# Will this change to a Trainium2 kernel pass its check?

The kernel runs 3 model parts in a row (gte, moonl, ernie) on the 8 cores of one Trainium2 chip. It is written with Tile and Bass and kept as a source tree under src/, which a build step joins into one file. The check builds it, runs it in the instruction-level simulator with the race detector on, and compares the outputs with a reference. The source before the change passes.

## The change

~~~diff
--- a/src/common/exchange.py
+++ b/src/common/exchange.py
@@ -2,7 +2,8 @@
 ARMS = 128
 SENT = 16
 FIRST_BITS = {1: 16, 2: 16, 3: 16, 4: 8, 5: 8, 6: 8, 7: 8}
-FIRST_GOT = sum(FIRST_BITS.values())
+FIRST_GOT_BY_DIE = [sum(n for r, n in FIRST_BITS.items() if r // 4 == d) for d in range(2)]
+FIRST_GOT = sum(FIRST_GOT_BY_DIE)
 GOT = 16
 def to_all(k, dst, src, arrived, sent, kind, pattern, **sizes):
     k.nc.gpsimd.remote_dma_broadcast_einops(dst, src, remote_sem=arrived, local_sem=sent, sizes=sizes or None, **{kind: pattern})
@@ -25,13 +26,16 @@
     first = PhysicalAddress.from_phys(logical_to_physical_core_id(arm.logical - arm.logical % 8))
     return first, get_dma_mask_from_physical(arm.pa.phys, first.phys)
 def to_first(k, slots, src, arrived):
+    pair = arrived if isinstance(arrived, tuple) else (arrived,)
+    gains = FIRST_GOT_BY_DIE if len(pair) > 1 else [FIRST_GOT]
     for arm in k.nc.gpsimd.switch_core_id(n=ARMS):
         r = arm.logical % 8
         if r:
             first, mask = route_to_first(arm)
             assert mask.bit_count() == FIRST_BITS[r], (arm.logical, mask)
-            k.nc.gpsimd.remote_dma(slots[r], src, remote_sem=arrived, local_sem=k.s.sent, pid=first.pnc, routing_id=first.rid, dma_engine_mask=mask)
-            k.nc.gpsimd.sem_inc(arrived, FIRST_GOT)
+            k.nc.gpsimd.remote_dma(slots[r], src, remote_sem=pair[r // 4 % len(pair)], local_sem=k.s.sent, pid=first.pnc, routing_id=first.rid, dma_engine_mask=mask)
+            for sem, n in zip(pair, gains):
+                k.nc.gpsimd.sem_inc(sem, n)
         if r == 0 or FIRST_BITS[r] < SENT:
             k.nc.gpsimd.sem_inc(k.s.sent, SENT - FIRST_BITS.get(r, 0))
 
--- a/src/common/fill.py
+++ b/src/common/fill.py
@@ -9,6 +9,8 @@
     def __call__(self, n):
         for _ in range(n):
             self.taken += next(self.steps, self) is not self
+    def beat(self, i, every):
+        self(i % every == every - 1)
     def to(self, n):
         self(n - self.taken)
     def rest(self):
--- a/src/common/sems.py
+++ b/src/common/sems.py
@@ -8,11 +8,11 @@
     "mtd", "op", "gt", "up", "ga", "hd", "dn", "pt", "su",
     "ro", "mt8", "mtp", "mtc", "lt", "la", "lx", "lz", "ltt", "rk", "rq", "qx", "lp", "kn", "ke", "qo_d", "qo_a", "ko", "rx", "y1", "y3",
     "fh", "fg", "fa", "fd", "fp", "fs", "mz",
-    "kp", "kev_a", "kev_d", "eq", "er", "erp", "es", "em", "emp", "ew", "ev", "en", "eo", "er2", "er3", "ex", "eg", "eh", "ed", "ef", "ey",
+    "kp", "kev_a", "kev_d", "ep", "er", "em", "ew", "en", "er3", "ex", "eh", "ed", "ef", "ey",
     "rwp", "rw", "rwa",
-    "hi", "xa", "xx1", "xp1_1", "xp1_2", "xp1_3", "l0", "xk", "xl", "xn", "xr", "xm", "xx2", "xp2_1", "xp2_2", "xp2_3", "l1", "xf1", "xp3_1", "xp3_2", "xp3_3", "xo", "xh", "x2A", "xf", "sent",
+    "hi", "xa", "xx1", "xp1_1", "xp1_2", "xp1_3", "l0", "xk", "xl", "xn", "xr", "xm", "xx2", "xp2_1", "xp2_2", "xp2_3", "l1", "l1b", "xf1", "xp3_1", "xp3_2", "xp3_3", "xo", "xh", "x2A", "xf", "sent",
     "s_mix", "s_x1", "s_part", "s_lat", "s_mmix", "s_h2", "s_mpart", "s_f1", "s_f2",
-    "done0", "done1", "done2",
+    "done0", "done1", "done1b", "done2",
 )
 def make(tc):
     s = SimpleNamespace(**{n: tc.alloc_semaphore(n) for n in NAMES})
--- a/src/ernie/attn.py
+++ b/src/ernie/attn.py
@@ -1,6 +1,6 @@
 from src.common.isa import ACT, ALU, AX, spread
 from src.common.stream import landed
-from src.ernie.config import COLS, NK, SCALE, SEQ, SPLIT
+from src.ernie.config import COLS, LESS, MAXIMA, MIXED, NEW_LESS, NK, SCALE, SCORES, SEQ, SPLIT, SUMS
 PARTS = ((6, 0, SPLIT), (7, SPLIT, NK - SPLIT))
 def bank(k, part):
     b, _, n = PARTS[part]
@@ -17,44 +17,46 @@
         pe.matmul(new[:, 8 * j : 8 * j + 8], e.eq6[:, 8, j : j + 1].to_broadcast([128, 128]), q, start=j == 0, stop=j == SEQ - 1)
     for part, (_, first, n) in enumerate(PARTS):
         for t in range(n):
+            k.fill(1)
             for j in range(SEQ):
                 last = pe.matmul(bank(k, part)[:, t, 8 * j : 8 * j + 8], e.kT[:, 11 * j + first + t, :], e.eq6[:, 0:8, j], start=t == 0 and j == 0, stop=t == n - 1 and j == SEQ - 1)
-        last.then_inc(s.es, 1)
+        last.then_inc(s.ep, 1)
     k.fill(6)
     pe.wait_ge(s.em, 4)
-    pe.transpose(k.bank.f32(4, 128, rows=(0, COLS)), e.m1[:], k.c.id_f[:]).then_inc(s.emp, 1)
+    pe.transpose(k.bank.f32(4, 128, rows=(0, COLS)), e.m1[:], k.c.id_f[:]).then_inc(s.ep, 1)
     k.fill(4)
     pe.wait_ge(s.em, 6)
     for part, (_, _, n) in enumerate(PARTS):
-        pe.matmul(bank(k, part), k.c.ones[:COLS, :], spread(e.dg[:], 1, n), start=False, stop=True, skip_group_check=True).then_inc(s.emp, 1)
-    pe.matmul(new, k.c.ones[:COLS, :], e.dg[:], start=False, stop=True, skip_group_check=True).then_inc(s.emp, 1)
+        pe.matmul(bank(k, part), k.c.ones[:COLS, :], spread(e.dg[:], 1, n), start=False, stop=True, skip_group_check=True).then_inc(s.ep, 1)
+    pe.matmul(new, k.c.ones[:COLS, :], e.dg[:], start=False, stop=True, skip_group_check=True).then_inc(s.ep, 1)
     k.fill(5)
     pe.wait_ge(s.ew, 2)
     for t in range(NK):
         last = pe.matmul(k.bank.f32(4, COLS), k.c.ones[:], e.pT[:, t, :], start=t == 0, stop=t == NK - 1)
-    last.then_inc(s.ev, 1)
+    last.then_inc(s.ep, 1)
     for j in range(SEQ):
+        k.fill(1)
         for t in range(NK):
             last = pe.matmul(k.bank.f32(6, COLS)[:, 8 * j : 8 * j + 8], e.vc[:, j, t, :], e.pT[:, t, 8 * j : 8 * j + 8], start=t == 0, stop=t == NK - 1)
-    last.then_inc(s.ev, 1)
-    k.fill(3)
+    last.then_inc(s.ep, 1)
+    k.fill.to(96)
 def act(k):
     act, e, s = k.nc.scalar, k.e, k.s
     for part, (_, first, n) in enumerate(PARTS):
-        act.wait_ge(s.emp, 2 + part)
+        act.wait_ge(s.ep, LESS[part])
         act.activation(e.pT[:, first : first + n, :], bank(k, part), ACT.Exp, scale=SCALE).then_inc(s.ew, 1)
-    act.wait_ge(s.emp, 4)
+    act.wait_ge(s.ep, NEW_LESS)
     act.activation(e.pn[:], k.bank.f32(5, COLS), ACT.Exp, scale=SCALE).then_inc(s.ew, 1)
 def dve(k):
     dve, e, s = k.nc.vector, k.e, k.s
     for part, dst in enumerate((e.m1, e.m2)):
-        dve.wait_ge(s.es, part + 1)
+        dve.wait_ge(s.ep, SCORES[part])
         dve.tensor_reduce(dst[:], bank(k, part).rearrange("p t c -> p c t"), axis=AX.X, op=ALU.max).then_inc(s.em, 1)
     dve.wait_ge(s.em, 1)
     dve.tensor_tensor(e.m1[:], e.m1[:], k.bank.f32(5, COLS), op=ALU.max).then_inc(s.em, 1)
     dve.wait_ge(s.em, 3)
     dve.tensor_tensor(e.m1[:], e.m1[:], e.m2[:], op=ALU.max).then_inc(s.em, 1)
-    dve.wait_ge(s.emp, 1)
+    dve.wait_ge(s.ep, MAXIMA)
     dve.tensor_reduce(e.m3[:], k.bank.f32(4, 128, rows=(0, COLS)), axis=AX.X, op=ALU.max).then_inc(s.em, 1)
     dve.wait_ge(s.em, 5)
     dve.tensor_scalar(e.dg[:], k.c.id[:COLS, :COLS], e.m3[:], -1.0, op0=ALU.mult, op1=ALU.mult).then_inc(s.em, 1)
@@ -63,11 +65,11 @@
     groups = lambda ap: ap.rearrange("p (j g) -> p j g", g=8)
     dve.wait_ge(s.ew, 3)
     dve.tensor_tensor(groups(e.pvn[:]), groups(e.pn[:]), spread(e.qk[:, 9, :], 2, 8), op=ALU.mult).then_inc(s.en, 1)
-    dve.wait_ge(s.ev, 1)
+    dve.wait_ge(s.ep, SUMS)
     dve.tensor_tensor(e.tot[:], k.bank.f32(4, COLS), e.pn[:], op=ALU.add).then_inc(s.en, 1)
     dve.wait_ge(s.en, 2)
     dve.reciprocal(e.tot[:], e.tot[:]).then_inc(s.en, 1)
-    dve.wait_ge(s.ev, 2)
+    dve.wait_ge(s.ep, MIXED)
     dve.tensor_tensor(e.pvn[:], k.bank.f32(6, COLS), e.pvn[:], op=ALU.add).then_inc(s.en, 1)
     dve.wait_ge(s.en, 4)
     dve.tensor_tensor(e.emix[:], e.pvn[:], e.tot[:], op=ALU.mult).then_inc(s.en, 1)
--- a/src/ernie/config.py
+++ b/src/ernie/config.py
@@ -4,4 +4,5 @@
 SPLIT = 6
 FT = 3
 SCALE = 0.088388348
+PROJ, SWAP, SCORES, MAXIMA, LESS, NEW_LESS, SUMS, MIXED, OUT, ROWS, TURNED, GATE, UP, DOWN, TOTAL = 1, 2, (3, 4), 5, (6, 7), 8, 9, 10, 11, 12, 13, 14, 15, 16, 17
 
--- a/src/ernie/mlp.py
+++ b/src/ernie/mlp.py
@@ -2,7 +2,7 @@
 from src.common.exchange import FIRST_GOT
 from src.common.isa import ACT, ALU
 from src.common.stream import landed
-from src.ernie.config import FT
+from src.ernie.config import DOWN, FT, GATE, TOTAL, UP
 def pe(k):
     pe, e, s = k.nc.tensor, k.e, k.s
     for name in ("ewg", "ewu", "ewd"):
@@ -13,25 +13,25 @@
         for f in range(FT):
             for t in range(8):
                 last = pe.matmul(out[:, f], w[:, t, f * 128 : f * 128 + 128], e.h2A[:, t, :], start=t == 0, stop=t == 7)
-        last.then_inc(s.eg, 1)
+        last.then_inc(s.ep, 1)
     pe.wait_ge(s.eh, 2)
     y = k.bank.f32(7, 192).rearrange("p (t n) -> p t n", t=8)
     for m in range(8):
         for f in range(FT):
             last = pe.matmul(y[:, m, :], e.ewd[:, f, m * 128 : m * 128 + 128], e.ehid[:, f, :], start=f == 0, stop=f == FT - 1)
-    last.then_inc(s.ed, 1)
+    last.then_inc(s.ep, 1)
 def act(k):
     act, e, s = k.nc.scalar, k.e, k.s
-    act.wait_ge(s.eg, 1)
+    act.wait_ge(s.ep, GATE)
     act.activation(e.eact[:], k.bank.f32(4, 72), ACT.Silu).then_inc(s.eh, 1)
-    act.wait_ge(s.ed, 1)
+    act.wait_ge(s.ep, DOWN)
     act.copy(e.epart[:], k.bank.f32(7, 192)).then_inc(s.ed, 1)
 def dve(k):
     dve, e, s = k.nc.vector, k.e, k.s
-    dve.wait_ge(s.eg, 2)
+    dve.wait_ge(s.ep, UP)
     dve.wait_ge(s.eh, 1)
     dve.tensor_tensor(e.ehid[:].rearrange("p f n -> p (f n)"), e.eact[:], k.bank.f32(5, 72), op=ALU.mult).then_inc(s.eh, 1)
-    dve.wait_ge(s.ed, 2)
+    dve.wait_ge(s.ed, 1)
     dve.tensor_copy(e.parts[:, 0, :], e.epart[:]).then_inc(s.ef, 1)
 def clear(k):
     k.nc.gpsimd.wait_ge(k.s.ko, 2)
@@ -42,7 +42,7 @@
     k.nc.gpsimd.wait_ge(k.s.ones, 7)
 def pool(k):
     e, s = k.e, k.s
-    k.nc.gpsimd.wait_ge(s.ed, 2)
+    k.nc.gpsimd.wait_ge(s.ed, 1)
     exchange.to_first(k, [e.parts[:, r, :] for r in range(8)], e.epart[:], s.xf)
 def finish_pe(k):
     pe, e, s = k.nc.tensor, k.e, k.s
@@ -50,8 +50,8 @@
     pe.wait_ge(s.xf, FIRST_GOT)
     for r in range(8):
         last = pe.matmul(k.bank.f32(6, 192), k.c.id[:], e.parts[:, r, :], start=r == 0, stop=r == 7)
-    last.then_inc(s.ey, 1)
-    pe.wait_ge(s.ey, 2)
+    last.then_inc(s.ep, 1)
+    pe.wait_ge(s.ey, 1)
     for half in range(2):
         for t in range(4):
             last = pe.transpose(k.bank.bf(4 + half, 512, rows=(0, 24))[:, t * 128 : t * 128 + 128], e.yT[:, 4 * half + t, :], k.c.id[:])
@@ -59,7 +59,7 @@
 def finish_dve(k):
     dve, e, s = k.nc.vector, k.e, k.s
     dve.wait_ge(s.x2A, FIRST_GOT)
-    dve.wait_ge(s.ey, 1)
+    dve.wait_ge(s.ep, TOTAL)
     out = e.yT[:].rearrange("p t (i r) -> p t r i", i=3)
     dve.tensor_tensor(out, k.bank.f32(6, 192).rearrange("p (t r i) -> p t r i", t=8, r=8), e.x2A[:].rearrange("p r (t i) -> p t r i", t=8), op=ALU.add).then_inc(s.ey, 1)
     dve.wait_ge(s.rwp, 4)
--- a/src/ernie/oproj.py
+++ b/src/ernie/oproj.py
@@ -4,6 +4,7 @@
 from src.common.isa import ACT, ALU, cast, spread
 from src.common.norms import act_rstd
 from src.common.stream import landed
+from src.ernie.config import OUT, ROWS, TURNED
 def out(k):
     return k.bank.f32(7, 48).rearrange("p (t n) -> p t n", t=8)
 def pe(k):
@@ -13,22 +14,22 @@
     for m in range(8):
         for g in range(8):
             last = pe.matmul(out(k)[:, m, :], e.ewo[:, g, m * 128 : m * 128 + 128], e.emix[:, g::8], start=g == 0, stop=g == 7)
-    last.then_inc(s.eo, 1)
-    k.fill(18)
+    last.then_inc(s.ep, 1)
+    k.fill(48)
     pe.wait_ge(s.nq, 6)
     for t in range(8):
         last = pe.matmul(k.bank.f32(5, 3), k.c.ones[:], e.esq2[:, t, :], start=t == 0, stop=t == 7)
     last.then_inc(s.ns, 1)
-    k.fill(6)
+    k.fill(24)
     pe.wait_ge(s.no, 7)
     for t in range(8):
         last = pe.transpose(k.bank.bf(4, 1024, rows=(0, 3))[:, t * 128 : t * 128 + 128], e.eh2[:, t, :], k.c.id[:])
-    last.then_inc(s.er2, 1)
-    k.fill.to(192)
+    last.then_inc(s.ep, 1)
+    k.fill.rest()
     pe.wait_ge(s.xh, GOT)
     for t in range(8):
         last = pe.transpose(k.bank.bf(6, 192)[:, 24 * t : 24 * t + 24], e.h2R[:, t * 128 : t * 128 + 128], k.c.id[:24, :24])
-    last.then_inc(s.er2, 1)
+    last.then_inc(s.ep, 1)
 def act(k):
     act, e, s = k.nc.scalar, k.e, k.s
     act.wait_ge(s.ex, 3)
@@ -37,7 +38,7 @@
     act_rstd(k, k.bank.f32(5, 3), 1024, k.c.eps[:, 1:2], 5, e.ers2[:])
 def dve(k):
     dve, e, s = k.nc.vector, k.e, k.s
-    dve.wait_ge(s.eo, 1)
+    dve.wait_ge(s.ep, OUT)
     dve.tensor_copy(e.xoS[:], out(k)[:, :, 3:6]).then_inc(s.ex, 1)
     dve.tensor_tensor(e.ex2[:], out(k)[:, :, 0:3], e.x6[:, 0], op=ALU.add).then_inc(s.ex, 1)
     dve.wait_ge(s.ex, 2)
@@ -51,11 +52,11 @@
     dve.tensor_tensor(e.eh2[:], e.exg2[:], spread(e.ers2[:], 1, 8), op=ALU.mult).then_inc(s.no, 1)
 def dve_rows(k):
     dve, e, s = k.nc.vector, k.e, k.s
-    dve.wait_ge(s.er2, 1)
+    dve.wait_ge(s.ep, ROWS)
     dve.tensor_copy(e.hrow[:], k.bank.bf(4, 1024, rows=(0, 3))).then_inc(s.er3, 1)
 def dve_all(k):
     dve, e, s = k.nc.vector, k.e, k.s
-    dve.wait_ge(s.er2, 2)
+    dve.wait_ge(s.ep, TURNED)
     dve.tensor_copy(e.h2A[:].rearrange("p t n -> p (t n)"), k.bank.bf(6, 192)).then_inc(s.er3, 1)
 def pool(k):
     pool, e, s = k.nc.gpsimd, k.e, k.s
--- a/src/ernie/qkv.py
+++ b/src/ernie/qkv.py
@@ -2,6 +2,7 @@
 from src.common.isa import ACT, ALU, cast, spread
 from src.common.norms import act_rstd
 from src.common.stream import landed
+from src.ernie.config import PROJ, SWAP
 def act(k):
     act, e, s = k.nc.scalar, k.e, k.s
     act.wait_ge(s.y3, 1)
@@ -23,10 +24,11 @@
         w, first = ((e.ewq, 128 * j), (e.ewk, 0), (e.ewv, 0))[max(0, j - 7)]
         for t in range(8):
             last = pe.matmul(ps[:, j], w[:, t, first : first + 128], e.eh6[:, :, t, :], start=t == 0, stop=t == 7)
-    last.then_inc(s.eq, 1)
+            k.fill.beat(t, 5)
+    last.then_inc(s.ep, 1)
     k.fill(3)
     pe.wait_ge(s.er, 1)
-    pe.matmul(k.bank.f32(5, 54), k.c.swap_f[:], e.qk[:, 0:9].rearrange("p j n -> p (j n)"), start=True, stop=True).then_inc(s.erp, 1)
+    pe.matmul(k.bank.f32(5, 54), k.c.swap_f[:], e.qk[:, 0:9].rearrange("p j n -> p (j n)"), start=True, stop=True).then_inc(s.ep, 1)
     k.fill(2)
 def dve(k):
     dve, e, s = k.nc.vector, k.e, k.s
@@ -35,11 +37,13 @@
     dve.wait_ge(s.ng, 5)
     dve.wait_ge(s.nr, 5)
     dve.tensor_tensor(e.eh6[:], e.exg[:], spread(e.ers[:].rearrange("p (s n) -> p s n", s=2), 2, 8), op=ALU.mult).then_inc(s.no, 1)
-    dve.wait_ge(s.eq, 1)
+def dve_turn(k):
+    dve, e, s = k.nc.vector, k.e, k.s
+    dve.wait_ge(s.ep, PROJ)
     dve.tensor_copy(e.qk[:].rearrange("p j n -> p (j n)"), k.bank.f32(4, 60)).then_inc(s.er, 1)
     dve.wait_ge(s.er, 1)
     dve.tensor_scalar(e.et[:], e.qk[:, 0:9], k.c.ecs[:, 0:1], None, op0=ALU.mult).then_inc(s.er, 1)
     dve.wait_ge(s.er, 2)
-    dve.wait_ge(s.erp, 1)
+    dve.wait_ge(s.ep, SWAP)
     dve.scalar_tensor_tensor(e.eq6[:].rearrange("p j n -> p (j n)"), k.bank.f32(5, 54), k.c.ecs[:, 1:2], e.et[:].rearrange("p j n -> p (j n)"), op0=ALU.mult, op1=ALU.add).then_inc(s.er, 1)
 
--- a/src/moonl/first.py
+++ b/src/moonl/first.py
@@ -45,6 +45,7 @@
     for f in range(len(HIDDEN)):
         for i in range(8):
             last = pe.matmul(out[:, i], m.mwd[:, f, i * 128 : i * 128 + 128], m.fhid[:, f, :], start=f == 0 and i == 0, stop=f == len(HIDDEN) - 1 and i == 7)
+        k.fill(1)
     last.then_inc(s.fd, 1)
     k.fill(24)
 def act(k):
--- a/src/moonl/plan.py
+++ b/src/moonl/plan.py
@@ -1,6 +1,6 @@
 from src.common.arena import ACTS, ACTS_END, END, KB, LAND, LAND_END, W1, W2, W3, stack
 from src.common.isa import BF, F32, P
-KEEP = stack(LAND + 16 * KB, LAND_END, ("land1", (64, 8, 1024), BF), ("latA", (P, 8, 2, 64), BF), ("krA", (96, 8, 64), BF), ("qA", (96, 8, 128), BF))
+KEEP = stack(LAND + 16 * KB, LAND_END, ("land1", (64, 4, 1024), BF), ("land1b", (64, 4, 1024), BF), ("latA", (P, 8, 2, 64), BF), ("krA", (96, 8, 64), BF), ("qA", (96, 8, 128), BF))
 MLP = {**stack(W1, W2, ("mwd", (P, 6, 1024), BF)), **stack(W2, W3, ("mwg", (P, 8, 704), BF), ("mwu", (P, 8, 704), BF))}
 OUT = stack(W3 + 34 * KB, END, ("mwo", (P, 8, 1024), BF))
 IN = stack(W3, W3 + 34 * KB, ("wq9", (P, 9, 12, 128), BF), ("wkv", (P, 8, 288), BF), ("lift", (P, 2, 2, 128), BF), ("tab", (64, 2, 16), BF), ("tab8", (64, 2, 8, 16), BF))
--- a/src/moonl/rows.py
+++ b/src/moonl/rows.py
@@ -1,4 +1,7 @@
 from src.common import exchange
+from src.common.exchange import FIRST_GOT_BY_DIE
+def landing(k, r):
+    return (k.m.land1, k.m.land1b)[r // 4][:, r % 4, :]
 def half(k, x):
     return k.bank.bf(2 + x, 512, rows=(0, 64))
 def pe(k):
@@ -19,9 +22,15 @@
     dve, m, s = k.nc.vector, k.m, k.s
     dve.wait_ge(s.rw, 3)
     dve.wait_ge(s.rwa, 1)
-    dve.tensor_copy(m.land1[:, 0, :], m.mrows[:]).then_inc(s.rw, 1)
+    dve.tensor_copy(landing(k, 0), m.mrows[:]).then_inc(s.rw, 1)
 def pool(k):
     k.nc.gpsimd.wait_ge(k.s.rw, 3)
     k.nc.gpsimd.wait_ge(k.s.rwa, 1)
-    exchange.to_first(k, [k.m.land1[:, r, :] for r in range(8)], k.m.mrows[:], k.s.l1)
+    exchange.to_first(k, [landing(k, r) for r in range(8)], k.m.mrows[:], (k.s.l1, k.s.l1b))
+def pool_done(k):
+    pool, s = k.nc.gpsimd, k.s
+    pool.wait_ge(s.rw, 4)
+    for arrived, n, done in ((s.l1, FIRST_GOT_BY_DIE[0], s.done1), (s.l1b, FIRST_GOT_BY_DIE[1], s.done1b)):
+        pool.wait_ge(arrived, n)
+        pool.sem_inc(done, 1)
 
--- a/src/schedule.py
+++ b/src/schedule.py
@@ -38,9 +38,8 @@
     items += [gate(s.s_lat, 4 * SENT), gate(s.mz, 1)] + m_loads.down_w(k) + e_loads.key_value_w(k)
     items += [gate(s.kev_a, 8), gate(s.kev_d, 9)] + e_loads.queries(k)
     items += [gate(s.s_mmix, SENT)] + values
-    out = e_loads.out_w(k)
-    items += [gate(s.s_f1, 3 * SENT), gate(s.s_h2, 3 * SENT)] + out[:2]
-    items += [gate(s.s_f2, 4 * SENT)] + out[2:] + e_loads.gate_w(k) + e_loads.down_w(k) + e_loads.up_w(k)
+    items += [gate(s.s_f2, 4 * SENT)] + e_loads.out_w(k)
+    items += e_loads.gate_w(k) + e_loads.up_w(k) + e_loads.down_w(k)
     return items
 def sp(k):
     nc, s = k.nc, k.s
@@ -78,13 +77,10 @@
     m_oproj.pool(k)
     m_first.pool(k)
     e_oproj.pool(k)
-    m_mlp.pool(k, (0, 1))
+    m_mlp.pool(k, (0, 1, 2))
     e_mlp.pool(k)
-    m_mlp.pool(k, (2,))
     m_rows.pool(k)
-    nc.gpsimd.wait_ge(s.rw, 4)
-    nc.gpsimd.wait_ge(s.l1, FIRST_GOT)
-    nc.gpsimd.sem_inc(s.done1, 1)
+    m_rows.pool_done(k)
     for sem, sends in ((s.s_mpart, 3), (s.s_f1, 3), (s.s_f2, 4), (s.sent, 7)):
         nc.gpsimd.wait_ge(sem, sends * SENT)
 def pe(k):
@@ -117,7 +113,6 @@
     e_attn.pe(k)
     e_oproj.pe(k)
     e_mlp.pe(k)
-    k.fill.rest()
     m_rows.pe(k)
     e_mlp.finish_pe(k)
 def act(k):
@@ -139,12 +134,10 @@
     e_qkv.act(k)
     m_mlp.act_up(k, (0,))
     e_attn.act(k)
-    m_mlp.act_up(k, (1,))
+    m_mlp.act_up(k, (1, 2))
     e_oproj.act(k)
-    m_mlp.act_up(k, (2,), back=False)
-    m_mlp.act_parts(k, (0, 1))
+    m_mlp.act_parts(k, (0, 1, 2))
     e_mlp.act(k)
-    m_mlp.act_parts(k, (2,))
     m_rows.act(k)
     e_mlp.finish_act(k)
 def dve(k):
@@ -164,13 +157,13 @@
     m_oproj.dve(k)
     m_first.dve(k)
     e_qkv.dve(k)
+    m_mlp.dve_up(k, (0,))
+    e_qkv.dve_turn(k)
     e_attn.dve(k)
-    m_mlp.dve_up(k, (0,))
     e_attn.dve_mix(k)
+    m_mlp.dve_up(k, (1, 2))
     e_oproj.dve(k)
-    m_mlp.dve_up(k, (1,))
     e_oproj.dve_rows(k)
-    m_mlp.dve_up(k, (2,))
     e_oproj.dve_all(k)
     e_mlp.dve(k)
     m_mlp.dve_sum(k, (0, 1, 2))
@@ -185,15 +178,18 @@
     s = k.s
     k.ga, k.ma = g_attn.describe(k), m_attn.describe(k)
     placed = [t[:] for part in (k.c, k.g, k.m, k.e) for t in vars(part).values()] + [k.bank.all[:]]
-    rows = {s.done0: k.g.land0[:], s.done1: k.m.land1[:]}
+    rows = {s.done0: k.g.land0[:], s.done1: k.m.land1[:], s.done1b: k.m.land1b[:]}
     done = {(sem, 1): [t] for sem, t in rows.items()} | {(s.done2, 2): [t for t in placed if all(t.tensor.name != r.tensor.name for r in rows.values())]}
     with tc.tile_critical(name="layers", done=done):
         for program in (sp, pool, pe, act, dve):
             program(k)
     out = outs[0][:, :].rearrange("(j r) d -> j r d", r=8)
+    out1 = outs[1][:, :].rearrange("(i r) d -> i r d", r=8)
     with tc.If(k.pid == 0):
-        nc.sync.dma_start(out[16:80], k.g.land0[0:64])
-        nc.sync.dma_start(out[0:16], k.g.land0[64:80])
-        nc.sync.dma_start(outs[1][:, :].rearrange("(i r) d -> i r d", r=8), k.m.land1[:])
+        for r in range(8):
+            nc.sync.dma_start(out[16:80, r], k.g.land0[0:64, r])
+            nc.sync.dma_start(out[0:16, r], k.g.land0[64:80, r])
+        for r in range(8):
+            nc.sync.dma_start(out1[:, r], m_rows.landing(k, r))
     nc.scalar.dma_start(outs[2][:, :], k.e.erows[:])
 
~~~

## Review

The change alters semaphores, the SP load order, fill counts and the remote landing rows. What order do SP and Pool follow in src/schedule.py before the change?

~~~text
$ cat -n src/schedule.py | sed -n '1,80p'
1	from types import SimpleNamespace
2	from src.common import arena, attention, consts, params, sems, stream
3	from src.common import exchange, fill, warm
4	from src.common.exchange import FIRST_GOT, SENT
5	from src.ernie import attn as e_attn
6	from src.ernie import keys as e_keys
7	from src.ernie import loads as e_loads
8	from src.ernie import mlp as e_mlp
9	from src.ernie import oproj as e_oproj
10	from src.ernie import plan as e_plan
11	from src.ernie import qkv as e_qkv
12	from src.gte import attn as g_attn
13	from src.gte import loads as g_loads
14	from src.gte import mlp as g_mlp
15	from src.gte import oproj as g_oproj
16	from src.gte import plan as g_plan
17	from src.gte import qkv as g_qkv
18	from src.gte import rows as g_rows
19	from src.gte import turn as g_turn
20	from src.moonl import attn as m_attn
21	from src.moonl import first as m_first
22	from src.moonl import inp as m_inp
23	from src.moonl import lift as m_lift
24	from src.moonl import loads as m_loads
25	from src.moonl import mlp as m_mlp
26	from src.moonl import oproj as m_oproj
27	from src.moonl import plan as m_plan
28	from src.moonl import proj as m_proj
29	from src.moonl import reorder as m_reorder
30	from src.moonl import rows as m_rows
31	def loads(k):
32	    s, gate = k.s, stream.gate
33	    values = e_loads.values(k)
34	    items = g_loads.own(k) + g_loads.up_w(k) + g_loads.down_w(k) + m_loads.queries(k)
35	    items += [gate(s.s_mix, 2 * SENT)] + m_loads.latent(k)
36	    items += [gate(s.s_x1, 3 * SENT)] + m_loads.out_w(k) + m_loads.gate_up_w(k)
37	    items += [gate(s.s_part, 3 * SENT), gate(s.dn, 4)] + e_loads.keys(k)
38	    items += [gate(s.s_lat, 4 * SENT), gate(s.mz, 1)] + m_loads.down_w(k) + e_loads.key_value_w(k)
39	    items += [gate(s.kev_a, 8), gate(s.kev_d, 9)] + e_loads.queries(k)
40	    items += [gate(s.s_mmix, SENT)] + values
41	    out = e_loads.out_w(k)
42	    items += [gate(s.s_f1, 3 * SENT), gate(s.s_h2, 3 * SENT)] + out[:2]
43	    items += [gate(s.s_f2, 4 * SENT)] + out[2:] + e_loads.gate_w(k) + e_loads.down_w(k) + e_loads.up_w(k)
44	    return items
45	def sp(k):
46	    nc, s = k.nc, k.s
47	    first = g_loads.inputs(k) + g_loads.out_w(k) + g_loads.gate_w(k)
48	    stream.issue(k, first, window=sems.RING)
49	    k.pid = nc.sync.partition_id()
50	    rest = loads(k)
51	    k.at = stream.places(first + rest)
52	    stream.issue(k, rest, len(first))
53	    nc.sync.wait_ge(s.rw, 2)
54	    nc.sync.wait_ge(s.l0, FIRST_GOT)
55	    nc.sync.nop().then_inc(s.done0, 1)
56	def pool(k):
57	    nc, s = k.nc, k.s
58	    consts.pool(k)
59	    g_qkv.pool_fill(k)
60	    g_qkv.pool(k, k.g.wkh, k.g.wk, "wk")
61	    g_turn.pool(k)
62	    g_qkv.pool(k, k.g.wqh, k.g.wq, "wq")
63	    exchange.hello(k)
64	    consts.pool_loads(k)
65	    attention.pool(k, k.ga)
66	    g_attn.pool(k)
67	    g_oproj.pool(k)
68	    m_reorder.pool(k)
69	    m_first.pool_clear(k)
70	    g_mlp.pool(k)
71	    m_inp.pool(k)
72	    m_proj.pool(k)
73	    m_lift.pool(k)
74	    g_rows.pool(k)
75	    attention.pool(k, k.ma)
76	    e_mlp.clear(k)
77	    m_attn.pool(k)
78	    m_oproj.pool(k)
79	    m_first.pool(k)
80	    e_oproj.pool(k)
~~~

Lines 31 to 44 of src/schedule.py give the load order, with gates on s_f1 and s_h2 (3*SENT) before the first two out_w items, which the change replaces by one gate on s_f2. What orders do the pool, PE, activation and vector programs follow from line 80 on?

~~~text
$ cat -n src/schedule.py | sed -n '80,159p'
80	    e_oproj.pool(k)
81	    m_mlp.pool(k, (0, 1))
82	    e_mlp.pool(k)
83	    m_mlp.pool(k, (2,))
84	    m_rows.pool(k)
85	    nc.gpsimd.wait_ge(s.rw, 4)
86	    nc.gpsimd.wait_ge(s.l1, FIRST_GOT)
87	    nc.gpsimd.sem_inc(s.done1, 1)
88	    for sem, sends in ((s.s_mpart, 3), (s.s_f1, 3), (s.s_f2, 4), (s.sent, 7)):
89	        nc.gpsimd.wait_ge(sem, sends * SENT)
90	def pe(k):
91	    k.pid_pe = k.nc.tensor.partition_id()
92	    k.nc.tensor.wait_ge(k.s.ones, 1)
93	    warm.keep(k, 6, 7)
94	    g_turn.pe(k, (0, 1, 2))
95	    g_turn.pe_biases(k)
96	    g_qkv.pe(k, 0)
97	    g_turn.pe(k, (3, 4))
98	    g_turn.pe_tables(k)
99	    g_qkv.pe(k, 1)
100	    g_qkv.pe(k, 2)
101	    g_qkv.pe_values(k)
102	    g_attn.pe(k, k.ga)
103	    g_turn.pe_own(k)
104	    params.pe(k)
105	    g_oproj.pe(k)
106	    g_mlp.pe(k)
107	    m_inp.pe(k)
108	    m_proj.pe(k)
109	    g_rows.pe(k)
110	    e_keys.pe(k)
111	    m_lift.pe(k)
112	    m_attn.pe(k, k.ma)
113	    m_oproj.pe(k)
114	    k.fill.give(m_mlp.steps(k))
115	    m_first.pe(k)
116	    e_qkv.pe(k)
117	    e_attn.pe(k)
118	    e_oproj.pe(k)
119	    e_mlp.pe(k)
120	    k.fill.rest()
121	    m_rows.pe(k)
122	    e_mlp.finish_pe(k)
123	def act(k):
124	    consts.act_loads(k)
125	    k.nc.scalar.preload_act_table_set("natural_log_exp_and_others")
126	    g_turn.act(k)
127	    g_qkv.act(k)
128	    attention.act(k, k.ga)
129	    g_turn.act_own(k)
130	    g_oproj.act(k)
131	    g_mlp.act(k)
132	    m_inp.act(k)
133	    m_proj.act(k)
134	    e_keys.act(k)
135	    m_lift.act(k)
136	    attention.act(k, k.ma)
137	    m_oproj.act(k)
138	    m_first.act(k)
139	    e_qkv.act(k)
140	    m_mlp.act_up(k, (0,))
141	    e_attn.act(k)
142	    m_mlp.act_up(k, (1,))
143	    e_oproj.act(k)
144	    m_mlp.act_up(k, (2,), back=False)
145	    m_mlp.act_parts(k, (0, 1))
146	    e_mlp.act(k)
147	    m_mlp.act_parts(k, (2,))
148	    m_rows.act(k)
149	    e_mlp.finish_act(k)
150	def dve(k):
151	    k.pid_dve = k.nc.vector.partition_id()
152	    g_turn.dve(k)
153	    g_qkv.dve(k)
154	    attention.dve(k, k.ga)
155	    params.dve(k)
156	    g_oproj.dve(k)
157	    g_mlp.dve(k)
158	    m_inp.dve(k)
159	    m_proj.dve(k)
~~~

The filler work is m_mlp.steps, so what are its steps and waits?

~~~text
$ cat -n src/moonl/mlp.py | sed -n '1,80p'
1	from src.common import exchange, mlp, norms
2	from src.common.exchange import GOT
3	from src.common.isa import ALU
4	from src.moonl.config import CFG
5	G0, D0, P0 = 6, 4, 3
6	def steps(k):
7	    pe, m, s = k.nc.tensor, k.m, k.s
8	    pe.wait_ge(s.no, 5)
9	    pe.wait_ge(s.xx2, 3 * GOT)
10	    for g in range(len(CFG.GROUPS)):
11	        yield from mlp.up_steps(k, CFG, m.h2[:], m.mwg, m.mwu, g, G0)
12	    yield from mlp.down_steps(k, CFG, m.mhid, m.mwd, G0)
13	def act_up(k, groups, back=True):
14	    k.nc.scalar.preload_act_table(CFG.FUNC)
15	    for g in groups:
16	        mlp.up_act(k, CFG, k.m.mact, g, G0)
17	    if back:
18	        k.nc.scalar.preload_act_table_set(norms.TABLES)
19	def act_parts(k, runs):
20	    for j in runs:
21	        mlp.part_act(k, CFG, k.m.mpart, j, D0)
22	def dve_up(k, groups):
23	    for g in groups:
24	        mlp.up_dve(k, CFG, k.m.mact, k.m.mhid, g, G0)
25	def dve_sum(k, runs):
26	    m, s = k.m, k.s
27	    mlp.sum_dve(k, CFG, m.x2[:].rearrange("p t n -> p (t n)"), m.mrecv, m.mu[:], (s.xp2_1, s.xp2_2, s.xp2_3), 3, runs)
28	def dve_last(k):
29	    dve, m, s = k.nc.vector, k.m, k.s
30	    dve.wait_ge(s.su, 6)
31	    dve.wait_ge(s.dn, D0 + 4)
32	    dve.tensor_tensor(m.y1T[:].rearrange("p t n -> p (t n)"), mlp.out(k, CFG, 0), m.mu[:], op=ALU.add).then_inc(s.y1, 1)
33	def pool(k, runs):
34	    m, s = k.m, k.s
35	    for j in runs:
36	        x = CFG.ORDER[j]
37	        k.nc.gpsimd.wait_ge(s.pt, P0 + j + 1)
38	        exchange.to_die(k, [(x, m.mrecv[:, x - 1], m.mpart[:, x - 1], (s.xp2_1, s.xp2_2, s.xp2_3)[x - 1])], s.s_mpart)
~~~

The schedule lines show e_attn.pe and e_attn.act beside the filler. What are the waits and banks of src/ernie/attn.py before the change?

~~~text
$ cat -n src/ernie/attn.py | sed -n '1,80p'
1	from src.common.isa import ACT, ALU, AX, spread
2	from src.common.stream import landed
3	from src.ernie.config import COLS, NK, SCALE, SEQ, SPLIT
4	PARTS = ((6, 0, SPLIT), (7, SPLIT, NK - SPLIT))
5	def bank(k, part):
6	    b, _, n = PARTS[part]
7	    return k.bank.f32(b, COLS * n).rearrange("p (t c) -> p t c", c=COLS)
8	def pe(k):
9	    pe, e, s = k.nc.tensor, k.e, k.s
10	    landed(k, pe, "vc")
11	    pe.wait_ge(s.er, 3)
12	    pe.wait_ge(s.kev_d, 9)
13	    pe.wait_ge(s.kev_a, 8)
14	    new = k.bank.f32(5, COLS)
15	    for j in range(SEQ):
16	        q = e.eq6[:, 0:8, j]
17	        pe.matmul(new[:, 8 * j : 8 * j + 8], e.eq6[:, 8, j : j + 1].to_broadcast([128, 128]), q, start=j == 0, stop=j == SEQ - 1)
18	    for part, (_, first, n) in enumerate(PARTS):
19	        for t in range(n):
20	            for j in range(SEQ):
21	                last = pe.matmul(bank(k, part)[:, t, 8 * j : 8 * j + 8], e.kT[:, 11 * j + first + t, :], e.eq6[:, 0:8, j], start=t == 0 and j == 0, stop=t == n - 1 and j == SEQ - 1)
22	        last.then_inc(s.es, 1)
23	    k.fill(6)
24	    pe.wait_ge(s.em, 4)
25	    pe.transpose(k.bank.f32(4, 128, rows=(0, COLS)), e.m1[:], k.c.id_f[:]).then_inc(s.emp, 1)
26	    k.fill(4)
27	    pe.wait_ge(s.em, 6)
28	    for part, (_, _, n) in enumerate(PARTS):
29	        pe.matmul(bank(k, part), k.c.ones[:COLS, :], spread(e.dg[:], 1, n), start=False, stop=True, skip_group_check=True).then_inc(s.emp, 1)
30	    pe.matmul(new, k.c.ones[:COLS, :], e.dg[:], start=False, stop=True, skip_group_check=True).then_inc(s.emp, 1)
31	    k.fill(5)
32	    pe.wait_ge(s.ew, 2)
33	    for t in range(NK):
34	        last = pe.matmul(k.bank.f32(4, COLS), k.c.ones[:], e.pT[:, t, :], start=t == 0, stop=t == NK - 1)
35	    last.then_inc(s.ev, 1)
36	    for j in range(SEQ):
37	        for t in range(NK):
38	            last = pe.matmul(k.bank.f32(6, COLS)[:, 8 * j : 8 * j + 8], e.vc[:, j, t, :], e.pT[:, t, 8 * j : 8 * j + 8], start=t == 0, stop=t == NK - 1)
39	    last.then_inc(s.ev, 1)
40	    k.fill(3)
41	def act(k):
42	    act, e, s = k.nc.scalar, k.e, k.s
43	    for part, (_, first, n) in enumerate(PARTS):
44	        act.wait_ge(s.emp, 2 + part)
45	        act.activation(e.pT[:, first : first + n, :], bank(k, part), ACT.Exp, scale=SCALE).then_inc(s.ew, 1)
46	    act.wait_ge(s.emp, 4)
47	    act.activation(e.pn[:], k.bank.f32(5, COLS), ACT.Exp, scale=SCALE).then_inc(s.ew, 1)
48	def dve(k):
49	    dve, e, s = k.nc.vector, k.e, k.s
50	    for part, dst in enumerate((e.m1, e.m2)):
51	        dve.wait_ge(s.es, part + 1)
52	        dve.tensor_reduce(dst[:], bank(k, part).rearrange("p t c -> p c t"), axis=AX.X, op=ALU.max).then_inc(s.em, 1)
53	    dve.wait_ge(s.em, 1)
54	    dve.tensor_tensor(e.m1[:], e.m1[:], k.bank.f32(5, COLS), op=ALU.max).then_inc(s.em, 1)
55	    dve.wait_ge(s.em, 3)
56	    dve.tensor_tensor(e.m1[:], e.m1[:], e.m2[:], op=ALU.max).then_inc(s.em, 1)
57	    dve.wait_ge(s.emp, 1)
58	    dve.tensor_reduce(e.m3[:], k.bank.f32(4, 128, rows=(0, COLS)), axis=AX.X, op=ALU.max).then_inc(s.em, 1)
59	    dve.wait_ge(s.em, 5)
60	    dve.tensor_scalar(e.dg[:], k.c.id[:COLS, :COLS], e.m3[:], -1.0, op0=ALU.mult, op1=ALU.mult).then_inc(s.em, 1)
61	def dve_mix(k):
62	    dve, e, s = k.nc.vector, k.e, k.s
63	    groups = lambda ap: ap.rearrange("p (j g) -> p j g", g=8)
64	    dve.wait_ge(s.ew, 3)
65	    dve.tensor_tensor(groups(e.pvn[:]), groups(e.pn[:]), spread(e.qk[:, 9, :], 2, 8), op=ALU.mult).then_inc(s.en, 1)
66	    dve.wait_ge(s.ev, 1)
67	    dve.tensor_tensor(e.tot[:], k.bank.f32(4, COLS), e.pn[:], op=ALU.add).then_inc(s.en, 1)
68	    dve.wait_ge(s.en, 2)
69	    dve.reciprocal(e.tot[:], e.tot[:]).then_inc(s.en, 1)
70	    dve.wait_ge(s.ev, 2)
71	    dve.tensor_tensor(e.pvn[:], k.bank.f32(6, COLS), e.pvn[:], op=ALU.add).then_inc(s.en, 1)
72	    dve.wait_ge(s.en, 4)
73	    dve.tensor_tensor(e.emix[:], e.pvn[:], e.tot[:], op=ALU.mult).then_inc(s.en, 1)
~~~

The lines of src/moonl/mlp.py show the filler yielding from mlp.up_steps and mlp.down_steps after waits on no and xx2. Which banks, waits and yields do those functions in src/common/mlp.py have?

~~~text
$ cat -n src/common/mlp.py | sed -n '1,80p'
1	from src.common.isa import ALU
2	SLOTS = 4
3	def bank(k, cfg, b, j):
4	    n = SLOTS * cfg.TOK
5	    return k.bank.f32(b, n, at=j * n)
6	def whole(k, cfg, b, g):
7	    return k.bank.f32(b, len(cfg.GROUPS[g]) * SLOTS * cfg.TOK)
8	def out(k, cfg, slot):
9	    return k.bank.f32(cfg.DOWN + slot, cfg.KT * cfg.TOK)
10	def up_steps(k, cfg, xp, wg, wu, g, g0):
11	    pe, s = k.nc.tensor, k.s
12	    if g >= 2:
13	        pe.wait_ge(s.hd, g0 + g - 1)
14	    for w, b, sem in ((wg, g % 2, s.gt), (wu, 2 + g % 2, s.up)):
15	        for j, f in enumerate(cfg.GROUPS[g]):
16	            first = cfg.TILES[f]
17	            dst = bank(k, cfg, b, j).rearrange("p (s n) -> p s n", s=SLOTS)
18	            for t in range(cfg.KT):
19	                last = pe.matmul(dst, w[:, t, first : first + 128], xp[:, :, t, :], start=t == 0, stop=t == cfg.KT - 1)
20	                if t == cfg.KT - 1 and f == cfg.GROUPS[g][-1]:
21	                    last.then_inc(sem, 1)
22	                yield
23	def up_act(k, cfg, buf, g, g0):
24	    act, s = k.nc.scalar, k.s
25	    src = whole(k, cfg, g % 2, g)
26	    act.wait_ge(s.gt, g0 + g + 1)
27	    if g >= 2:
28	        act.wait_ge(s.hd, g0 + g - 1)
29	    act.activation(buf[:, g % 2, : src.shape[1]], src, cfg.FUNC).then_inc(s.ga, 1)
30	def up_dve(k, cfg, buf, hid, g, g0):
31	    dve, s = k.nc.vector, k.s
32	    src, tiles = whole(k, cfg, 2 + g % 2, g), cfg.GROUPS[g]
33	    dve.wait_ge(s.up, g0 + g + 1)
34	    dve.wait_ge(s.ga, g0 + g + 1)
35	    dst = hid[:, tiles[0] : tiles[-1] + 1, :].rearrange("p m n -> p (m n)")
36	    dve.tensor_tensor(dst, buf[:, g % 2, : src.shape[1]], src, op=ALU.mult).then_inc(s.hd, 1)
37	def down_steps(k, cfg, hid, wd, g0):
38	    pe, s = k.nc.tensor, k.s
39	    for slot in cfg.ORDER:
40	        ps = out(k, cfg, slot)
41	        for g, tiles in enumerate(cfg.GROUPS):
42	            if slot == cfg.ORDER[0]:
43	                pe.wait_ge(s.hd, g0 + (max(g + 1, len(cfg.GROUPS) - 1) if cfg.DOWN < 4 else g + 1))
44	            for f in tiles:
45	                for m in range(cfg.KT):
46	                    last = pe.matmul(ps[:, m * cfg.TOK : (m + 1) * cfg.TOK], wd[:, f, m * 128 : (m + 1) * 128], hid[:, f, slot * cfg.TOK : (slot + 1) * cfg.TOK],
47	                                     start=f == 0 and m == 0, stop=f == len(cfg.TILES) - 1 and m == cfg.KT - 1)
48	                    if f == len(cfg.TILES) - 1 and m == cfg.KT - 1:
49	                        last.then_inc(s.dn, 1)
50	                    yield
51	def part_act(k, cfg, part, j, d0):
52	    act, s = k.nc.scalar, k.s
53	    x = cfg.ORDER[j]
54	    act.wait_ge(s.dn, d0 + j + 1)
55	    act.copy(part[:, x - 1], out(k, cfg, x)).then_inc(s.pt, 1)
56	def sum_dve(k, cfg, x, recv, u, arrived, u0, runs=range(SLOTS - 1)):
57	    dve, s = k.nc.vector, k.s
58	    for j in runs:
59	        slot = cfg.ORDER[j]
60	        dve.wait_ge(arrived[slot - 1], 16)
61	        if j:
62	            dve.wait_ge(s.su, u0 + j)
63	        dve.tensor_tensor(u, u if j else x, recv[:, slot - 1], op=ALU.add).then_inc(s.su, 1)
~~~

The filler's bodies in src/common/mlp.py get CFG from src/moonl/config.py. What group sizes, bank numbers, run order and function does that configuration give?

~~~text
$ grep -rnE '.*' src/moonl/config.py
1:from types import SimpleNamespace
2:from src.common.isa import ACT
3:KT, TOK = 8, 64
4:HIDDEN = [128 * f for f in range(5)] + [576]
5:GROUPS = [(0, 1), (2, 3), (4, 5)]
6:FIRST = 3
7:FUNC = ACT.Silu
8:SCALE = 0.132680694
9:BLOCKS = 4
10:CFG = SimpleNamespace(KT=KT, TOK=TOK, TILES=HIDDEN, GROUPS=GROUPS, FUNC=FUNC, DOWN=0, ORDER=(1, 3, 2, 0))
~~~

Filler counts follow: 32 steps per up group, 96 for three, 48 per down slot, and the first down step waits for hd 8, which the vector engine now gives only after dve_mix. The hazards are fills past 96 before MIXED, the SP gates s_f1 and s_h2, the act tables and the ep counts. The fill counts in src/ernie/qkv.py are part of what decides how far the filler gets before vector up group 0 and before MIXED. What fills and waits does that file have before the change?

~~~text
$ grep -rnE '.*' src/ernie/qkv.py
1:from src.common.consts import col
2:from src.common.isa import ACT, ALU, cast, spread
3:from src.common.norms import act_rstd
4:from src.common.stream import landed
5:def act(k):
6:    act, e, s = k.nc.scalar, k.e, k.s
7:    act.wait_ge(s.y3, 1)
8:    act.activation(e.esq[:], e.x6[:], ACT.Square).then_inc(s.nq, 1)
9:    act.wait_ge(s.ns, 7)
10:    act_rstd(k, k.bank.f32(7, 6), 1024, k.c.eps[:, 1:2], 4, e.ers[:])
11:def pe(k):
12:    pe, e, s = k.nc.tensor, k.e, k.s
13:    pe.wait_ge(s.nq, 5)
14:    for t in range(8):
15:        last = pe.matmul(k.bank.f32(7, 6).rearrange("p (s n) -> p s n", s=2), k.c.ones[:], e.esq[:, :, t, :], start=t == 0, stop=t == 7)
16:    last.then_inc(s.ns, 1)
17:    k.fill(6)
18:    for name in ("ewk", "ewv", "ewq"):
19:        landed(k, pe, name)
20:    pe.wait_ge(s.no, 6)
21:    ps = k.bank.f32(4, 60).rearrange("p (j s n) -> p j s n", j=10, s=2)
22:    for j in range(10):
23:        w, first = ((e.ewq, 128 * j), (e.ewk, 0), (e.ewv, 0))[max(0, j - 7)]
24:        for t in range(8):
25:            last = pe.matmul(ps[:, j], w[:, t, first : first + 128], e.eh6[:, :, t, :], start=t == 0, stop=t == 7)
26:    last.then_inc(s.eq, 1)
27:    k.fill(3)
28:    pe.wait_ge(s.er, 1)
29:    pe.matmul(k.bank.f32(5, 54), k.c.swap_f[:], e.qk[:, 0:9].rearrange("p j n -> p (j n)"), start=True, stop=True).then_inc(s.erp, 1)
30:    k.fill(2)
31:def dve(k):
32:    dve, e, s = k.nc.vector, k.e, k.s
33:    dve.wait_ge(s.y3, 1)
34:    dve.tensor_tensor(e.exg[:], e.x6[:], spread(cast(col(k, "ernie_g_a"), 3), 1, 2), op=ALU.mult).then_inc(s.ng, 1)
35:    dve.wait_ge(s.ng, 5)
36:    dve.wait_ge(s.nr, 5)
37:    dve.tensor_tensor(e.eh6[:], e.exg[:], spread(e.ers[:].rearrange("p (s n) -> p s n", s=2), 2, 8), op=ALU.mult).then_inc(s.no, 1)
38:    dve.wait_ge(s.eq, 1)
39:    dve.tensor_copy(e.qk[:].rearrange("p j n -> p (j n)"), k.bank.f32(4, 60)).then_inc(s.er, 1)
40:    dve.wait_ge(s.er, 1)
(44 lines in all)
~~~

Steps taken reach 30 after m_first.pe, 51 after e_qkv.pe and 83 before fill.to(96) if NK is 11 and SEQ 6, so no down step precedes MIXED. The SP gates were possibly the one drain of s_h2. Who uses s_h2, ep's old names and the changed counts?

~~~text
$ grep -rnE 's_h2|s_f1|s_f2|s\.(eq|erp|es|emp|ev|eo|er2|eg|ed|ey|l1|l0|done1|ep|l1b)\b|land1|FIRST_GOT\b|^(NK|SEQ|SPLIT|COLS)|fill\.' src
src/gte/mlp.py:18:        fill.run(mlp.up_steps(k, CFG, g.x1T[:], g.wg, g.wu, j, 0))
src/gte/mlp.py:19:    fill.run(mlp.down_steps(k, CFG, g.hid, g.wd, 0))
src/gte/rows.py:16:    exchange.to_first(k, [k.g.land0[:, r, :] for r in range(8)], k.g.rows[:], k.s.l0)
src/ernie/config.py:2:COLS = SEQ * GROUP
src/ernie/config.py:3:NK = 11
src/ernie/config.py:4:SPLIT = 6
src/ernie/mlp.py:2:from src.common.exchange import FIRST_GOT
src/ernie/mlp.py:16:        last.then_inc(s.eg, 1)
src/ernie/mlp.py:22:    last.then_inc(s.ed, 1)
src/ernie/mlp.py:25:    act.wait_ge(s.eg, 1)
src/ernie/mlp.py:27:    act.wait_ge(s.ed, 1)
src/ernie/mlp.py:28:    act.copy(e.epart[:], k.bank.f32(7, 192)).then_inc(s.ed, 1)
src/ernie/mlp.py:31:    dve.wait_ge(s.eg, 2)
src/ernie/mlp.py:34:    dve.wait_ge(s.ed, 2)
src/ernie/mlp.py:45:    k.nc.gpsimd.wait_ge(s.ed, 2)
src/ernie/mlp.py:50:    pe.wait_ge(s.xf, FIRST_GOT)
src/ernie/mlp.py:53:    last.then_inc(s.ey, 1)
src/ernie/mlp.py:54:    pe.wait_ge(s.ey, 2)
src/ernie/mlp.py:61:    dve.wait_ge(s.x2A, FIRST_GOT)
src/ernie/mlp.py:62:    dve.wait_ge(s.ey, 1)
src/ernie/mlp.py:64:    dve.tensor_tensor(out, k.bank.f32(6, 192).rearrange("p (t r i) -> p t r i", t=8, r=8), e.x2A[:].rearrange("p r (t i) -> p t r i", t=8), op=ALU.add).then_inc(s.ey, 1)
src/ernie/attn.py:22:        last.then_inc(s.es, 1)
src/ernie/attn.py:25:    pe.transpose(k.bank.f32(4, 128, rows=(0, COLS)), e.m1[:], k.c.id_f[:]).then_inc(s.emp, 1)
src/ernie/attn.py:29:        pe.matmul(bank(k, part), k.c.ones[:COLS, :], spread(e.dg[:], 1, n), start=False, stop=True, skip_group_check=True).then_inc(s.emp, 1)
src/ernie/attn.py:30:    pe.matmul(new, k.c.ones[:COLS, :], e.dg[:], start=False, stop=True, skip_group_check=True).then_inc(s.emp, 1)
src/ernie/attn.py:35:    last.then_inc(s.ev, 1)
src/ernie/attn.py:39:    last.then_inc(s.ev, 1)
src/ernie/attn.py:44:        act.wait_ge(s.emp, 2 + part)
src/ernie/attn.py:46:    act.wait_ge(s.emp, 4)
src/ernie/attn.py:51:        dve.wait_ge(s.es, part + 1)
src/ernie/attn.py:57:    dve.wait_ge(s.emp, 1)
src/ernie/attn.py:66:    dve.wait_ge(s.ev, 1)
src/ernie/attn.py:70:    dve.wait_ge(s.ev, 2)
src/ernie/qkv.py:26:    last.then_inc(s.eq, 1)
src/ernie/qkv.py:29:    pe.matmul(k.bank.f32(5, 54), k.c.swap_f[:], e.qk[:, 0:9].rearrange("p j n -> p (j n)"), start=True, stop=True).then_inc(s.erp, 1)
src/ernie/qkv.py:38:    dve.wait_ge(s.eq, 1)
src/ernie/qkv.py:43:    dve.wait_ge(s.erp, 1)
src/ernie/oproj.py:16:    last.then_inc(s.eo, 1)
src/ernie/oproj.py:26:    last.then_inc(s.er2, 1)
src/ernie/oproj.py:27:    k.fill.to(192)
(66 lines in all)
~~~

The list was cut at 40 of 66 lines, so it did not yet show s_h2; it gives NK 11, SPLIT 6 and no ep. In which lines of src/ do s_h2, the l1 and land1 names and the done names stand?

~~~text
$ grep -rnE 's_h2|s_f1\b|s_f2\b|s_mpart|s_mmix|s_lat\b|\bl1\b|land1|done[0-9]|s\.(er2|es|emp|ev|eg|eo|eq|erp|ed|ey)\b.*$^|SEQ =|s\.sent|dma_reset|sem_clear' src
src/ernie/config.py:1:GROUP, SEQ = 8, 6
src/ernie/mlp.py:66:    dve.tensor_copy(e.erows[:, 0:512], k.bank.bf(4, 512, rows=(0, 24))).then_inc(s.done2, 1)
src/ernie/mlp.py:70:    act.copy(e.erows[:, 512:1024], k.bank.bf(5, 512, rows=(0, 24))).then_inc(s.done2, 1)
src/ernie/oproj.py:64:    exchange.to_partner(k, e.xoR[:], e.xoS[:], s.xo, s.sent)
src/ernie/oproj.py:66:    exchange.to_all(k, e.h2R[:], e.hrow[:], s.xh, s.sent, "repeat", "R i n -> S (R i) n")
src/moonl/proj.py:70:    exchange.to_all(k, m.krA[64:96], m.krT[64:96, :], s.xk, s.s_lat, "repeat", "R p f -> S p R f")
src/moonl/proj.py:72:    exchange.to_all(k, m.latA[:].rearrange("p r t n -> p r (t n)"), m.latT[:].rearrange("p t n -> p (t n)"), s.xl, s.s_lat, "repeat", "R p f -> S p R f")
src/moonl/proj.py:74:    exchange.to_all(k, m.qA[0:64], m.qn[:], s.xn, s.s_lat, "rearrange", "R (h d) S n -> S d R (h n)", h=2)
src/moonl/proj.py:76:    exchange.to_all(k, m.qA[64:96], m.qr[:].rearrange("p x h n -> p x (h n)"), s.xr, s.s_lat, "rearrange", "R (S d) x c -> S (x d) R c", d=16)
src/moonl/first.py:27:    exchange.to_die(k, [(x, m.hF[:, SLOT.index(x)], m.hF[:, OWN], s.xf1) for x in range(1, 4)], s.s_f1)
src/moonl/first.py:77:                        (3, m.frecv[:, 2, 0], m.fpart[:, three], s.xp3_3), (3, m.frecv[:, 2, 1], m.fpart[:, two], s.xp3_3)], s.s_f2)
src/moonl/mlp.py:38:        exchange.to_die(k, [(x, m.mrecv[:, x - 1], m.mpart[:, x - 1], (s.xp2_1, s.xp2_2, s.xp2_3)[x - 1])], s.s_mpart)
src/moonl/attn.py:46:    k.nc.gpsimd.wait_ge(k.s.s_lat, 4 * SENT)
src/moonl/attn.py:48:    exchange.to_all(k, m.mixR[:], m.mix[:], k.s.xm, k.s.s_mmix, "rearrange", "R (S i) b n -> S (b i) R n", i=16)
src/moonl/rows.py:22:    dve.tensor_copy(m.land1[:, 0, :], m.mrows[:]).then_inc(s.rw, 1)
src/moonl/rows.py:26:    exchange.to_first(k, [k.m.land1[:, r, :] for r in range(8)], k.m.mrows[:], k.s.l1)
src/moonl/plan.py:3:KEEP = stack(LAND + 16 * KB, LAND_END, ("land1", (64, 8, 1024), BF), ("latA", (P, 8, 2, 64), BF), ("krA", (96, 8, 64), BF), ("qA", (96, 8, 128), BF))
src/moonl/oproj.py:51:    exchange.to_die(k, [(x, k.m.h2[:, x], k.m.h2[:, 0], k.s.xx2) for x in range(1, 4)], k.s.s_h2)
src/schedule.py:38:    items += [gate(s.s_lat, 4 * SENT), gate(s.mz, 1)] + m_loads.down_w(k) + e_loads.key_value_w(k)
src/schedule.py:40:    items += [gate(s.s_mmix, SENT)] + values
src/schedule.py:42:    items += [gate(s.s_f1, 3 * SENT), gate(s.s_h2, 3 * SENT)] + out[:2]
src/schedule.py:43:    items += [gate(s.s_f2, 4 * SENT)] + out[2:] + e_loads.gate_w(k) + e_loads.down_w(k) + e_loads.up_w(k)
src/schedule.py:55:    nc.sync.nop().then_inc(s.done0, 1)
src/schedule.py:86:    nc.gpsimd.wait_ge(s.l1, FIRST_GOT)
src/schedule.py:87:    nc.gpsimd.sem_inc(s.done1, 1)
src/schedule.py:88:    for sem, sends in ((s.s_mpart, 3), (s.s_f1, 3), (s.s_f2, 4), (s.sent, 7)):
src/schedule.py:188:    rows = {s.done0: k.g.land0[:], s.done1: k.m.land1[:]}
src/schedule.py:189:    done = {(sem, 1): [t] for sem, t in rows.items()} | {(s.done2, 2): [t for t in placed if all(t.tensor.name != r.tensor.name for r in rows.values())]}
src/schedule.py:197:        nc.sync.dma_start(outs[1][:, :].rearrange("(i r) d -> i r d", r=8), k.m.land1[:])
src/common/exchange.py:11:    to_all(k, k.c.hello[:], k.c.zero[0:16, 0:16], k.s.hi, k.s.sent, "repeat", "R p f -> S p R f")
src/common/exchange.py:33:            k.nc.gpsimd.remote_dma(slots[r], src, remote_sem=arrived, local_sem=k.s.sent, pid=first.pnc, routing_id=first.rid, dma_engine_mask=mask)
src/common/exchange.py:36:            k.nc.gpsimd.sem_inc(k.s.sent, SENT - FIRST_BITS.get(r, 0))
src/common/sems.py:13:    "hi", "xa", "xx1", "xp1_1", "xp1_2", "xp1_3", "l0", "xk", "xl", "xn", "xr", "xm", "xx2", "xp2_1", "xp2_2", "xp2_3", "l1", "xf1", "xp3_1", "xp3_2", "xp3_3", "xo", "xh", "x2A", "xf", "sent",
src/common/sems.py:14:    "s_mix", "s_x1", "s_part", "s_lat", "s_mmix", "s_h2", "s_mpart", "s_f1", "s_f2",
src/common/sems.py:15:    "done0", "done1", "done2",
~~~

Grep over src/ shows s_h2 at three places: its name at src/common/sems.py:14, the send at src/moonl/oproj.py:51 and the SP gate at src/schedule.py:42 that the diff deletes. Open: does the simulator report s_h2 left without a wait, and is a semaphore handle a tuple for to_first?

~~~text
$ grep -rnE '[Ss]emaphore[^"]*(race|not ordered|unordered|never waited|still pending|at the end|kernel end|no wait)|(race|kernel.s end|end of the kernel)[^"]*[Ss]emaphore|class \w*Sem\w*(Handle)?\b|def then_inc' lib/concourse
(library or docs, not printed)
~~~

lib/concourse/bass_primitives_rust.pyi:40 gives SemaphoreHandle as a class of its own; nothing printed says it is a tuple, so the single case of to_first likely stays. What happens at the end of a run with transfers outstanding, in lib/concourse/bass_interp.py?

~~~text
$ cat -n lib/concourse/bass_interp.py | sed -n '5462,5535p'
(library or docs, not printed)
~~~

Lines 5479 to 5492 of lib/concourse/bass_interp.py answer it: at the end of a program, where the race detector and check_outstanding_dma are on, the simulator raises if a DMA's semaphore increment was waited for by no engine of the core. Does the run end with a semaphore race on s_h2?

## Verdict

1. The change folds PE counts into ep, moves filler and vector work, splits land1 and drops two SP gates.
2. Filler: up groups take 96 steps. m_first gives 30, e_qkv 6+10+3+2=21, attention 11+6+4+5+6=32: 83, then to(96). The first down step, which waits for hd 8, follows MIXED, so up_dve(1,2) is not blocked; up_dve(0) needs 32 steps, present before PROJ. No cycle found.
3. ep: the PE order gives 1 to 17 as in config.
4. Bytes: land1 and land1b fill the old 16 KB.
5. l1 gets 3*16=48, l1b 4*8=32; Pool waits for l1 before done1 and for l1b before done1b.
6. Open: act tables for Silu in e_mlp.act, Tile's handling of the 24 output DMAs, then_inc after a fill in m_first.
7. Weighing most: grep shows s_h2 sent at src/moonl/oproj.py:51 and waited for at src/schedule.py:42 alone. The diff deletes that gate; the final Pool list at line 88 holds s_mpart, s_f1, s_f2 and sent, without s_h2. bass_interp.py:5479 raises at program end, where the race detector and check_outstanding_dma are on, for a DMA increment no engine of the core waited for. The report class was not read; semaphore race is likely.

Forecast: semaphore race.

## The check

~~~text
tile_stack_gte_moonl_ernie.py: 45 modules, 1893 lines
E   concourse.bass_interp.WorkerRaceCondition: Worker process crashed during simulation: 2 (exit code 1), 3 (exit code 1), 4 (exit code 1), 5 (exit code 1), 6 (exit code 1), 7 (exit code 1), 8 (exit code 1)
E   Worker 2 raised bass_rust.SemaphoreRace: Pool (I-9484) clears semaphore 224:s_h2 from 48 to 0 but is not ordered after these increments of it, which may then land after it:
E     Pool (I-2913) (incremented it to 16)
E     Pool (I-2914) (incremented it to 32)
E     Pool (I-2915) (incremented it to 48)
E   (The other workers' errors are in this exception's `raised`, and on stderr.)
1 failed
~~~

## Finding the cause

The run ended in SemaphoreRace: Pool clears s_h2 (224) from 48 to 0 unordered after three Pool instructions that raised it to 16, 32 and 48. The class is the one forecast; the message names a clear of s_h2. Where does the final Pool wait list now stand in the changed src/schedule.py, and which sends does it hold?

~~~text
$ cat -n src/schedule.py | sed -n '31,90p'
31	def loads(k):
32	    s, gate = k.s, stream.gate
33	    values = e_loads.values(k)
34	    items = g_loads.own(k) + g_loads.up_w(k) + g_loads.down_w(k) + m_loads.queries(k)
35	    items += [gate(s.s_mix, 2 * SENT)] + m_loads.latent(k)
36	    items += [gate(s.s_x1, 3 * SENT)] + m_loads.out_w(k) + m_loads.gate_up_w(k)
37	    items += [gate(s.s_part, 3 * SENT), gate(s.dn, 4)] + e_loads.keys(k)
38	    items += [gate(s.s_lat, 4 * SENT), gate(s.mz, 1)] + m_loads.down_w(k) + e_loads.key_value_w(k)
39	    items += [gate(s.kev_a, 8), gate(s.kev_d, 9)] + e_loads.queries(k)
40	    items += [gate(s.s_mmix, SENT)] + values
41	    items += [gate(s.s_f2, 4 * SENT)] + e_loads.out_w(k)
42	    items += e_loads.gate_w(k) + e_loads.up_w(k) + e_loads.down_w(k)
43	    return items
44	def sp(k):
45	    nc, s = k.nc, k.s
46	    first = g_loads.inputs(k) + g_loads.out_w(k) + g_loads.gate_w(k)
47	    stream.issue(k, first, window=sems.RING)
48	    k.pid = nc.sync.partition_id()
49	    rest = loads(k)
50	    k.at = stream.places(first + rest)
51	    stream.issue(k, rest, len(first))
52	    nc.sync.wait_ge(s.rw, 2)
53	    nc.sync.wait_ge(s.l0, FIRST_GOT)
54	    nc.sync.nop().then_inc(s.done0, 1)
55	def pool(k):
56	    nc, s = k.nc, k.s
57	    consts.pool(k)
58	    g_qkv.pool_fill(k)
59	    g_qkv.pool(k, k.g.wkh, k.g.wk, "wk")
60	    g_turn.pool(k)
61	    g_qkv.pool(k, k.g.wqh, k.g.wq, "wq")
62	    exchange.hello(k)
63	    consts.pool_loads(k)
64	    attention.pool(k, k.ga)
65	    g_attn.pool(k)
66	    g_oproj.pool(k)
67	    m_reorder.pool(k)
68	    m_first.pool_clear(k)
69	    g_mlp.pool(k)
70	    m_inp.pool(k)
71	    m_proj.pool(k)
72	    m_lift.pool(k)
73	    g_rows.pool(k)
74	    attention.pool(k, k.ma)
75	    e_mlp.clear(k)
76	    m_attn.pool(k)
77	    m_oproj.pool(k)
78	    m_first.pool(k)
79	    e_oproj.pool(k)
80	    m_mlp.pool(k, (0, 1, 2))
81	    e_mlp.pool(k)
82	    m_rows.pool(k)
83	    m_rows.pool_done(k)
84	    for sem, sends in ((s.s_mpart, 3), (s.s_f1, 3), (s.s_f2, 4), (s.sent, 7)):
85	        nc.gpsimd.wait_ge(sem, sends * SENT)
86	def pe(k):
87	    k.pid_pe = k.nc.tensor.partition_id()
88	    k.nc.tensor.wait_ge(k.s.ones, 1)
89	    warm.keep(k, 6, 7)
90	    g_turn.pe(k, (0, 1, 2))
~~~

Does a wait on s_h2 remain in any line of the changed src/, and where do the sends counted on it stand?

~~~text
$ grep -rnE s_h2 src
src/moonl/oproj.py:51:    exchange.to_die(k, [(x, k.m.h2[:, x], k.m.h2[:, 0], k.s.xx2) for x in range(1, 4)], k.s.s_h2)
src/common/sems.py:14:    "s_mix", "s_x1", "s_part", "s_lat", "s_mmix", "s_h2", "s_mpart", "s_f1", "s_f2",
~~~

The message names s_h2 for worker 2; other workers may name more. Does check.log name any other semaphore or race besides s_h2?

~~~text
$ grep -rnE 'SemaphoreRace|RaceCondition|clears semaphore|Worker [0-9]+ raised' check.log
29:bass_rust.SemaphoreRace: Pool (I-9484) clears semaphore 224:s_h2 from 48 to 0 but is not ordered after these increments of it, which may then land after it:
46:bass_rust.SemaphoreRace: Pool (I-9484) clears semaphore 224:s_h2 from 48 to 0 but is not ordered after these increments of it, which may then land after it:
63:bass_rust.SemaphoreRace: Pool (I-9484) clears semaphore 224:s_h2 from 48 to 0 but is not ordered after these increments of it, which may then land after it:
80:bass_rust.SemaphoreRace: Pool (I-9484) clears semaphore 224:s_h2 from 48 to 0 but is not ordered after these increments of it, which may then land after it:
97:bass_rust.SemaphoreRace: Pool (I-9484) clears semaphore 224:s_h2 from 48 to 0 but is not ordered after these increments of it, which may then land after it:
114:bass_rust.SemaphoreRace: Pool (I-9484) clears semaphore 224:s_h2 from 48 to 0 but is not ordered after these increments of it, which may then land after it:
131:bass_rust.SemaphoreRace: Pool (I-9484) clears semaphore 224:s_h2 from 48 to 0 but is not ordered after these increments of it, which may then land after it:
148:E   concourse.bass_interp.WorkerRaceCondition: Worker process crashed during simulation: 2 (exit code 1), 3 (exit code 1), 4 (exit code 1), 5 (exit code 1), 6 (exit code 1), 7 (exit code 1), 8 (exit code 1)
149:E   Worker 2 raised bass_rust.SemaphoreRace: Pool (I-9484) clears semaphore 224:s_h2 from 48 to 0 but is not ordered after these increments of it, which may then land after it:
~~~

The grep of src/ shows s_h2 in two lines, the send at src/moonl/oproj.py:51 and its name at src/common/sems.py:14, so no wait is left; check.log names s_h2 alone in its SemaphoreRace lines. Does the check pass once the final Pool loop at src/schedule.py:84 waits for its three sends too?

The message names Pool I-9484, which clears semaphore 224, s_h2, from 48 to 0 without being ordered after the increments to 16, 32 and 48 by Pool I-2913, I-2914 and I-2915. Those are likely the three sends of m.h2[:, 0] at src/moonl/oproj.py:51, with x from 1 to 3 and s_h2 as local semaphore. Before the change, SP waited for gate(s.s_h2, 3 * SENT) at line 42 of src/schedule.py, ahead of the first ewo pieces. The change merged that line into the s_f2 gate at line 41 and removed this wait, the one that src/ had for s_h2. The Pool loop at lines 84 and 85 drains s_mpart, s_f1, s_f2 and sent without s_h2, so nothing ties the end of those sends to the clear.

~~~diff
--- a/src/schedule.py
+++ b/src/schedule.py
@@ -81,7 +81,7 @@
     e_mlp.pool(k)
     m_rows.pool(k)
     m_rows.pool_done(k)
-    for sem, sends in ((s.s_mpart, 3), (s.s_f1, 3), (s.s_f2, 4), (s.sent, 7)):
+    for sem, sends in ((s.s_h2, 3), (s.s_mpart, 3), (s.s_f1, 3), (s.s_f2, 4), (s.sent, 7)):
         nc.gpsimd.wait_ge(sem, sends * SENT)
 def pe(k):
     k.pid_pe = k.nc.tensor.partition_id()
~~~

The check likely passes: Pool waits for s_h2 at 3 * 16 = 48 in its last loop, after the output rows are released, so the clear is ordered behind all three sends, and the later ewo gate stays as the change set it.

~~~text
tile_stack_gte_moonl_ernie.py: 45 modules, 1893 lines
Relative error of output 0 in the simulator: 3.685e-03
Relative error of output 1 in the simulator: 6.470e-03
Relative error of output 2 in the simulator: 8.159e-03
1 passed
~~~

## Why

Line 51 of src/moonl/oproj.py passes m.h2[:, 0], x from 1 to 3 and s_h2 to exchange.to_die. Before the change, the load list of src/schedule.py held gate(s.s_h2, 3 * SENT); the change removed it, and the grep of the changed src/ shows no wait on s_h2. The check ended in SemaphoreRace: Pool clears s_h2 from 48 to 0 but is not ordered after its increments to 16, 32 and 48. The output does not tie those three instructions to line 51 by name. Adding (s.s_h2, 3) to the final Pool loop was the one edit, and that run passed. In these versions, the check passed with a wait for 3 * SENT on s_h2, in the SP load list or in the final Pool loop, and failed at the clear with neither.

Read before the verdict: src/schedule.py:1-80, src/schedule.py:80-159, src/moonl/mlp.py:1-80, src/ernie/attn.py:1-80, src/common/mlp.py:1-80, lib/concourse/bass_interp.py:5462-5535.
